# Will this change to a Trainium2 kernel pass its check?

The kernel runs 3 model parts in a row (gemma, jetmoe, whisper) on the 8 cores of one Trainium2 chip. It is written with Tile and Bass and kept as a source tree under src/, which a build step joins into one file. The check builds it, runs it in the instruction-level simulator with the race detector on, and compares the outputs with a reference. The source before the change passes.

## The change

~~~diff
--- a/src/common/plan.py
+++ b/src/common/plan.py
@@ -132,7 +132,7 @@
         "self_pT": 6,
         "self_mix": 5,
         "memT": (0, 1),
-        "kv_beside_sums": (4, 1),
+        "kv_beside_sums": (1, 4),
         "kv": (2, 3, 4),
         "kv_last": (6, 7),
         "columns": (5, 6),
--- a/src/whisper/order.py
+++ b/src/whisper/order.py
@@ -28,16 +28,15 @@
 def first_keys(k, banks):
     k.kv_banks, k.psum = "kv_beside_sums", borrowed(banks)
     k.bg = Background(k, kv_units(k), reads)
-    k.bg.run("T00 T01 k_bias K00 T10 T11 K01 K10 K11")
+    k.bg.run("T00 T01 k_bias T10 T11")
     k.bg.settle()
     k.psum = k.map.bank
 def first_norm(k, meanwhile):
     ln1_normalize(k)
-    k.bg.run("T20 T21")
+    k.bg.run("K00 K01 T20 T21")
     k.bg.settle()
-    k.warm(2, 4)
     ln1_transpose(k)
-    k.bg.run("K20 K21")
+    k.bg.run("K10 K11")
     k.bg.settle()
     out = residual_columns(k)
     project_qkv(k, 0)
@@ -54,7 +53,7 @@
     self_scores(k, 0)
     self_scores(k, 1)
     evacuate_v(k)
-    run("T30 T31 M0")
+    run("K20 K21 T30")
     k.warm(1, 0)
     self_softmax(k, 0)
     self_softmax(k, 1)
@@ -62,27 +61,26 @@
     k.warm(1, 0)
     self_mix_o(k)
     gather_mix_o(k)
-    run("K30")
+    run("M0")
     self_transposes_c(k)
+    run("T31")
+    self_scores(k, 2)
     run("T40")
-    self_scores(k, 2)
-    run("T41")
     self_softmax(k, 2)
-    run("K31 T50")
+    run("K30 T41")
     self_mix_transpose(k, (2,))
     k.warm(1, 4)
     self_mix_c(k)
     gather_mix_c(k)
     row_tables(k)
     clear_middle_head(k)
-    run("T51 M2 K40")
-    k.bg.settle()
-    swap_k(k, 0, 4)
+    run("K31 T50 K40")
 def first_residual(k):
     run = k.bg.run
-    run("own K41")
+    run("own M2 T51")
+    swap_k(k, 0, 4)
     k.res1 = residual(k, "residual", k.xb, 4, 0, "res1")
-    o_projection(k, lambda: run("K50"), lambda: run("K51"))
+    o_projection(k, lambda: run("K41 K50"), lambda: run("K51"))
 def queries(k):
     bg = k.bg
     bg.run("norms M4 v_bias")
@@ -106,13 +104,13 @@
     swap_v(k, f, f + 1)
 def scores(k):
     cross_scores(k, 0)
-    cross_qc_tile(k)
     cross_softmax(k, 0)
     value(k, 2)
+    value(k, 3)
+    cross_qc_tile(k)
     cross_scores(k, 1)
     cross_softmax(k, 1)
     k.nc.scalar.preload_act_table_set("gelu_apprx_tanh_and_others")
-    value(k, 3)
     value(k, 4, load=False)
     cross_norm(k, 0)
     value(k, 5, load=False)
~~~

## Review

No result has been printed yet; the change reorders background units in src/whisper/order.py and swaps the banks of kv_beside_sums in src/common/plan.py. Which files does src/ hold, so that the definitions behind these names can be located?

~~~text
$ wc -l src/*
     1 src/NAME
   206 src/build.py
    52 src/common/arena.py
    25 src/common/constants.py
    32 src/common/context.py
   115 src/common/exchange.py
    15 src/common/handover.py
    50 src/common/matmul.py
    58 src/common/norms.py
    48 src/common/order.py
   156 src/common/plan.py
    24 src/common/registers.py
    56 src/common/ring.py
    36 src/common/spread.py
    19 src/common/steps.py
    68 src/common/stream.py
    25 src/common/topology.py
    22 src/common/types.py
    43 src/gemma/attention.py
    29 src/gemma/config.py
    28 src/gemma/down.py
    55 src/gemma/loads.py
    47 src/gemma/mlp.py
    42 src/gemma/oproj.py
   106 src/gemma/order_attention.py
    87 src/gemma/order_mlp.py
    75 src/gemma/plan.py
    74 src/gemma/qkv.py
    71 src/jetmoe/combine.py
    65 src/jetmoe/config.py
    54 src/jetmoe/dispatch.py
   116 src/jetmoe/down.py
    30 src/jetmoe/loads.py
   114 src/jetmoe/order.py
    95 src/jetmoe/overflow.py
    68 src/jetmoe/plan.py
    79 src/jetmoe/route.py
    85 src/jetmoe/routed.py
    61 src/jetmoe/shared.py
    17 src/main.py
   130 src/schedule.py
    59 src/whisper/columns.py
    25 src/whisper/config.py
   111 src/whisper/cross_attn.py
   100 src/whisper/cross_kv.py
    31 src/whisper/layer_norm.py
    38 src/whisper/loads.py
    98 src/whisper/mlp.py
   147 src/whisper/order.py
   104 src/whisper/plan.py
    73 src/whisper/prologue.py
    61 src/whisper/self_attn.py
  3426 total
~~~

The listing shows src/whisper/order.py with 147 lines and src/common/plan.py with 156 lines, both touched by the change. What does the whisper order do before and after the moved units in lines 1 to 76?

~~~text
$ cat -n src/whisper/order.py | sed -n '1,76p'
1	from src.common.order import Background, look_back
2	from src.common.spread import feature_columns
3	from src.common.types import P
4	from src.whisper.columns import co_projection, o_projection, residual
5	from src.whisper.config import NK
6	from src.whisper.cross_attn import (
7	    cross_mix, cross_norm, cross_out, cross_q, cross_q_tiles, cross_qc_tile, cross_scores, cross_softmax,
8	    cross_spread, cross_transpose, fold_cq, spread_cq, swap_cq,
9	)
10	from src.whisper.cross_kv import borrowed, kv_units, reads, swap_k, swap_v
11	from src.whisper.layer_norm import ln1_normalize, ln1_transpose
12	from src.whisper.loads import late_loads
13	from src.whisper.mlp import (
14	    down, exchange_partials, final_residual, fold_up, gather_output, mlp, reduce_columns, store,
15	)
16	from src.whisper.prologue import clear_middle_head, constants, core_registers, qkv_bias, residual_columns, row_tables
17	from src.whisper.self_attn import (
18	    evacuate_qk, evacuate_v, gather_mix_c, gather_mix_o, project_qkv, self_mix_c, self_mix_o, self_mix_transpose,
19	    self_scores, self_softmax, self_transposes, self_transposes_c, swap_c,
20	)
21	def before_x(k):
22	    k.nc.scalar.preload_act_table_set("natural_log_exp_and_others")
23	    constants(k)
24	    core_registers(k)
25	def spread_vectors(k):
26	    feature_columns(k, k.rowsA, k.lnA, k.map.bank("ln_rows", [P, NK, 2]))()
27	    qkv_bias(k)
28	def first_keys(k, banks):
29	    k.kv_banks, k.psum = "kv_beside_sums", borrowed(banks)
30	    k.bg = Background(k, kv_units(k), reads)
31	    k.bg.run("T00 T01 k_bias K00 T10 T11 K01 K10 K11")
32	    k.bg.settle()
33	    k.psum = k.map.bank
34	def first_norm(k, meanwhile):
35	    ln1_normalize(k)
36	    k.bg.run("T20 T21")
37	    k.bg.settle()
38	    k.warm(2, 4)
39	    ln1_transpose(k)
40	    k.bg.run("K20 K21")
41	    k.bg.settle()
42	    out = residual_columns(k)
43	    project_qkv(k, 0)
44	    project_qkv(k, 1)
45	    out()
46	    evacuate_qk(k)
47	    swap_c(k)
48	    project_qkv(k, 2)
49	    meanwhile()
50	    k.kv_banks = "kv"
51	def self_attention(k):
52	    run, k.bg.loads = k.bg.run, late_loads(k)
53	    self_transposes(k)
54	    self_scores(k, 0)
55	    self_scores(k, 1)
56	    evacuate_v(k)
57	    run("T30 T31 M0")
58	    k.warm(1, 0)
59	    self_softmax(k, 0)
60	    self_softmax(k, 1)
61	    self_mix_transpose(k, (0, 1))
62	    k.warm(1, 0)
63	    self_mix_o(k)
64	    gather_mix_o(k)
65	    run("K30")
66	    self_transposes_c(k)
67	    run("T40")
68	    self_scores(k, 2)
69	    run("T41")
70	    self_softmax(k, 2)
71	    run("K31 T50")
72	    self_mix_transpose(k, (2,))
73	    k.warm(1, 4)
74	    self_mix_c(k)
75	    gather_mix_c(k)
76	    row_tables(k)
~~~

The listing shows src/whisper/cross_kv.py with 100 lines, the likely home of the background units. What do the T and K units read and write, and which banks do they take?

~~~text
$ cat -n src/whisper/cross_kv.py | sed -n '1,80p'
1	from itertools import count
2	from src.common.matmul import accumulate, affine, copy, turn
3	from src.common.types import ACT, ALU, BF16, DVE, F32, P, ts
4	from src.whisper.config import HF, NF, NK
5	from src.whisper.prologue import vector_units
6	def borrowed(tiles):
7	    def place(what, shape, dtype, turn):
8	        bank, (p, *dims) = tiles[turn % len(tiles)][:], shape
9	        bank = bank if dtype == F32 else bank.bitcast(dtype)
10	        if len(dims) == 1:
11	            return bank[0:p, 0 : dims[0]]
12	        return bank[0:p, 0 : dims[0] * dims[1]].rearrange("p (a c) -> p a c", a=dims[0])
13	    return place
14	def transpose(k, f, half):
15	    def unit():
16	        pt = k.psum("memT", [P, 5, P], BF16, half)
17	        k.last = turn(k.nc, k.const.ident, [(pt[:, a, :], k.mem[f][:, 5 * half + a :: NK]) for a in range(5)])
18	        dst = k.memT[:, 5 * half : 5 * half + 5, ts(f, P)]
19	        return lambda: copy(k.nc, (DVE, ACT)[half], dst, pt[:])
20	    return unit
21	def k_heads(k, f, n, bank):
22	    cell = {}
23	    dst, bias = k.kn[:, HF * n + 128 * f : HF * n + 128 * f + 128], k.b_ckf[:, n : n + 1]
24	    cols = slice(192 * n, 192 * n + 128)
25	    def multiply(half):
26	        pairs = [(k.w_ck[half][:, a, cols], k.memT[:, 5 * half + a, ts(f, P)]) for a in range(5)]
27	        k.last = accumulate(k.nc, cell["ps"][:], pairs, first=half == 0, last=half == 1)
28	    def first():
29	        cell["ps"] = bank([P, P])
30	        multiply(0)
31	    def second():
32	        multiply(1)
33	        ps = cell["ps"]
34	        if n == 0:
35	            return lambda: k.nc.vector.tensor_scalar(out=dst, in0=ps[:], scalar1=bias, scalar2=None, op0=ALU.add)
36	        return lambda: affine(k.nc, ACT, dst, ps[:], 1.0, bias)
37	    def whole():
38	        first()
39	        return second()
40	    return first, second, whole
41	def k_middle(k, f, bank):
42	    def unit():
43	        ps = bank([P, P])
44	        for a in range(NK):
45	            for b in range(2):
46	                k.nc.tensor.matmul(
47	                    ps[64 * b : 64 * b + 64, :], lhsT=k.w_ck[a // 5][:, a % 5, 128:192],
48	                    rhs=k.memT[:, a, ts(f + b, P)], start=a == 0, stop=a == NK - 1,
49	                )
50	        def out():
51	            for b in range(2):
52	                half = slice(64 * b, 64 * b + 64)
53	                affine(k.nc, ACT, k.kco[0:64, ts(f + b, P)], ps[half, :], 1.0, k.b_ckf[half, 2:3])
54	        return out
55	    return unit
56	def v_frames(k, f, bank):
57	    cell = {}
58	    def pairs(half):
59	        return [(k.memT[:, 5 * half + a, ts(f, P)], k.w_cv[half][:, a, :]) for a in range(5)]
60	    def first():
61	        cell["ps"] = bank([P, 320])
62	        k.last = accumulate(k.nc, cell["ps"][:], pairs(0), last=False)
63	    def second():
64	        ps = cell["ps"]
65	        k.last = accumulate(k.nc, ps[:], pairs(1), first=False)
66	        return lambda: k.nc.vector.tensor_tensor(out=k.vn[:, f, :], in0=ps[:], in1=k.b_cvb[:], op=ALU.add)
67	    return first, second
68	def reads(name, pending):
69	    return pending[0] == "T" and name[0] != "T" and pending[1] == name[1]
70	def kv_units(k):
71	    turns = count()
72	    def bank(shape):
73	        return k.psum(k.kv_banks, shape, F32, next(turns))
74	    units = vector_units(k, bank)
75	    for f in range(NF):
76	        v = v_frames(k, f, bank)
77	        for n in range(2):
78	            units[f"T{f}{n}"] = transpose(k, f, n)
79	            for part, unit in zip(("a", "b", ""), k_heads(k, f, n, bank)):
80	                units[f"K{f}{n}{part}"] = unit
~~~

The listing shows src/common/plan.py with 156 lines, and the change edits its kv_beside_sums entry. Which other whisper tags share banks 1 and 4?

~~~text
$ cat -n src/common/plan.py | sed -n '80,156p'
80	PLAN = {"all": _ALL, "gemma": _GEMMA, "jetmoe": _JETMOE, "whisper": _WHISPER}
81	BANKS = {
82	    "gemma": {
83	        "xT": (0, 1, 6),
84	        "k": 2,
85	        "v": 3,
86	        "q": (4, 5),
87	        "rot": 7,
88	        "scores": 6,
89	        "pT": 1,
90	        "mix": 7,
91	        "g_a2": 0,
92	        "g_m2": 2,
93	        "y": (2, 3),
94	        "row_y": 1,
95	        "row_x": 7,
96	        "row_z": 0,
97	        "sum_y": 0,
98	        "sum_x": 6,
99	        "sum_z": 0,
100	        "x1T": 0,
101	        "r2": 6,
102	        "w_gate": (4, 2),
103	        "w_up": (5, 3),
104	        "w_gate_section": (0, 2, 4),
105	        "w_up_section": (1, 3, 5),
106	        "y2": (6, 7),
107	    },
108	    "jetmoe": {
109	        "route": 5,
110	        "weigh": 4,
111	        "all": tuple(range(N_BANKS)),
112	        "x_turned": (6, 0),
113	        "shared": (0, 0, 6, 0),
114	        "shared_turned": (6, 7),
115	        "shared_rows": (6, 7),
116	        "gathered": (1, 2, 3, 4, 5, 7),
117	        "dense": (1, 2, 3, 6),
118	        "cut": ({"vector": 0, "scalar": 1}, {"vector": 2, "scalar": 3}, {"vector": 4}, {"scalar": 5}),
119	        "turned": ((6, 7), (6, 7), (6, 7), (6, 7)),
120	        "sums": ({"vector": 0, "scalar": 1}, {"vector": 2, "scalar": 3}, {"vector": 2}, {"scalar": 3}),
121	    },
122	    "whisper": {
123	        "ln_rows": 5,
124	        "b_qkv": 4,
125	        "hT": (7, 5),
126	        "x_own": 4,
127	        "qk": 6,
128	        "v": 7,
129	        "qkT": 5,
130	        "qkcT": 7,
131	        "self_scores": (6, 5, 7),
132	        "self_pT": 6,
133	        "self_mix": 5,
134	        "memT": (0, 1),
135	        "kv_beside_sums": (4, 1),
136	        "kv": (2, 3, 4),
137	        "kv_last": (6, 7),
138	        "columns": (5, 6),
139	        "gram": 7,
140	        "cq_rows": 0,
141	        "cq_gb": 5,
142	        "cq": 7,
143	        "cqT": 7,
144	        "cqcT": 5,
145	        "cross_scores": (0, 3),
146	        "cross_pT": (0, 1, 3, 4),
147	        "norm": 0,
148	        "cross_mix": (2, 5),
149	        "upgb": 4,
150	        "x2T": 7,
151	        "up": (0, 1, 2, 3, 4),
152	        "spread3": 6,
153	        "down": (7, 5, 0),
154	        "reduce": 4,
155	    },
156	}
~~~

plan.py lines 134 to 136 show memT at banks 0 and 1, kv_beside_sums at 4 and 1, kv at 2, 3, 4; b_qkv and x_own also hold 4. What do the settle and run rules do in src/common/order.py?

~~~text
$ cat -n src/common/order.py | sed -n '1,48p'
1	from concourse import mybir
2	from src.common.types import P
3	def run(steps, count=None):
4	    while count is None or count > 0:
5	        try:
6	            next(steps)
7	        except StopIteration:
8	            return
9	        if count is not None:
10	            count -= 1
11	def start_after(tc, what, earlier, reason="keep bulk loads out of the exchange's way"):
12	    data = mybir.DependencyInfo(mybir.DependencyClass.Sync, mybir.DependencyReason.DATA)
13	    tc.add_manual_dep(what, earlier.ins.name, data, reason=reason)
14	def ignore(tc, later, earlier, reason):
15	    for one in earlier:
16	        tc.declare_no_dep(later.ins, one.ins, reason=reason)
17	def look_back(nc, tiles):
18	    nc.sync.keepalive_nop([nc.sync.lower_ap(tile[:]) for tile in tiles])
19	WIDTH = 512
20	def make_zeros(k, region):
21	    zeros = k.map.tile(region, "zeros", [P, WIDTH])
22	    k.nc.vector.memset(zeros[:], 0.0)
23	    return zeros
24	class Warm:
25	    def __init__(self, k, zeros, place=None):
26	        self.k, self.zeros = k, zeros
27	        self.place = place or (lambda bank: k.map.bank(bank, [P, WIDTH]))
28	    def __call__(self, count, bank):
29	        out, zeros = self.place(bank), self.zeros
30	        for _ in range(count):
31	            self.k.nc.tensor.matmul(out[:], zeros[:, 0:P], zeros[:], start=True, stop=True)
32	class Background:
33	    def __init__(self, k, units, needs):
34	        self.k, self.units, self.needs = k, units, needs
35	        self.evacuate, self.pending = None, ""
36	        self.loads = []
37	    def run(self, names, load=True):
38	        for name in names.split():
39	            assert not self.pending or not self.needs(name, self.pending), (name, self.pending)
40	            after = self.units.pop(name)()
41	            self.settle()
42	            self.evacuate, self.pending = after, name
43	            if self.loads and load:
44	                self.k.stream.behind([self.loads.pop(0)], self.k.last)
45	    def settle(self):
46	        if self.evacuate:
47	            self.evacuate()
48	        self.evacuate, self.pending = None, ""
~~~

order.py lines 37 to 48 show that run asserts the T pairing, emits the unit, then settles the previous one. cross_kv.py calls vector_units. How many turns do k_bias, own, norms and v_bias take, and which tiles do they write?

~~~text
$ cat -n src/whisper/prologue.py | sed -n '1,73p'
1	import concourse.bass as bass
2	from src.common.constants import select
3	from src.common.matmul import copy, product, turn
4	from src.common.registers import by_core
5	from src.common.spread import feature_columns, gather_columns, spread_row
6	from src.common.types import ACT, ALU, AX, BF16, DVE, P, PE
7	from src.whisper.config import CW, EPS, HF, MASKED, NA, NB, NK, T, TC
8	def core_registers(k):
9	    values = dict(
10	        o_at=lambda r: 32 * (r % 2), c_at=lambda r: 128 - 128 * (r % 2), col0=lambda r: CW * r,
11	        k_at=lambda r: HF * (r % 2), t_at=lambda r: TC * (r % 2),
12	    )
13	    for name, value in by_core(k, PE, k.nc.tensor, values).items():
14	        setattr(k, name, value)
15	def constants(k):
16	    nc = k.nc
17	    nc.gpsimd.memset(k.mask[:], 0.0)
18	    select(nc, k.mask[:], ALU.is_ge, MASKED, 0, 1, -1)
19	    nc.vector.memset(k.second[:, 0:1], 0.0)
20	    nc.vector.memset(k.second[:, 1:2], 1.0)
21	    nc.vector.memset(k.eps[:], EPS)
22	    for t in (k.QA, k.QB, k.QC):
23	        nc.vector.memset(t[:], 0.0)
24	    with nc.allow_low_precision("sums of one 1 and zeros"):
25	        by_row = k.const.ident[:].rearrange("p (r s) -> p s r", s=16)
26	        nc.vector.tensor_reduce(out=k.every16[:], in_=by_row, axis=AX, op=ALU.add)
27	def clear_middle_head(k):
28	    for t in (k.kco, k.kcr):
29	        k.nc.gpsimd.memset(t[64:128, :], 0.0)
30	def row_tables(k):
31	    nc = k.nc
32	    nc.gpsimd.memset(k.sel[:], 1.0)
33	    nc.gpsimd.memset(k.tok[:], 0.0)
34	    nc.gpsimd.memset(k.tokC[:], 0.0)
35	    for j, n in enumerate((NA, NB)):
36	        select(nc, k.sel[:, j, 0:64], ALU.is_ge, 0.0, n - 1, -1, 0)
37	        select(nc, k.sel[:, j, 64:128], ALU.is_ge, 0.0, -n, 1, 0)
38	        cols = k.tok[:, j, 0:NA] if j == 0 else k.tok[:, j, NA:T]
39	        select(nc, cols, ALU.not_equal, 1.0, 0, 1, -1)
40	        select(nc, cols, ALU.not_equal, 1.0, -n, 1, -1)
41	    select(nc, k.tokC[:], ALU.not_equal, 1.0, -2 * NB, 1, -1)
42	def qkv_bias(k):
43	    ps = k.map.bank("b_qkv", [T, 3, CW])
44	    spread_row(k, ps[:], k.b_qkv[:])
45	    copy(k.nc, ACT, k.b_qkvb[:], ps[:])
46	def own_columns(k, m):
47	    return bass.ds(k.col0 + m, CW // 2, 2)
48	def residual_columns(k):
49	    pt = k.map.bank("x_own", [80, 2, T], BF16)
50	    turn(k.nc, k.const.ident, [(pt[:, m, :], k.x[:, own_columns(k, m)]) for m in range(2)])
51	    return lambda: copy(k.nc, DVE, k.xb[:], pt[:])
52	def vector_units(k, bank):
53	    nc = k.nc
54	    def k_bias():
55	        ps = bank([P, 3])
56	        for n in range(2):
57	            gather_columns(k, ps[:, n : n + 1], k.b_ck[:, 192 * n : 192 * n + 128])
58	        for lo in (0, 64):
59	            gather_columns(k, ps[lo : lo + 64, 2:3], k.b_ck[:, 128:192])
60	        return lambda: copy(nc, DVE, k.b_ckf[:], ps[:])
61	    def norms():
62	        return feature_columns(k, k.rowsB, k.lnB, bank([P, NK, 4]))
63	    def own():
64	        ps = bank([80, 2, 7])
65	        for m in range(2):
66	            product(nc, ps[:, m, 0:4], k.rowsB[:, own_columns(k, m)], k.const.ident[:4, :4])
67	            gather_columns(k, ps[:, m, 4:7], k.rowsO[:, m::2])
68	        return lambda: copy(nc, DVE, k.own[:], ps[:])
69	    def v_bias():
70	        ps = bank([P, 320])
71	        spread_row(k, ps[:], k.b_cv[:])
72	        return lambda: copy(nc, ACT, k.b_cvb[:], ps[:])
73	    return dict(k_bias=k_bias, norms=norms, own=own, v_bias=v_bias)
~~~

prologue.py lines 54 to 72 show each vector unit taking one turn. New hazard: order.py emits T10 before settling k_bias; borrowed takes tiles by turn, k_bias at turn 0 and T10 at half 0, hence the same tile. The turn order makes K00, K01, K10, K11 take banks 4, 1, 4, 1 during first_norm. How does src/common/arena.py place a bank and free the former tile in it?

~~~text
$ cat -n src/common/arena.py | sed -n '1,52p'
1	from src.common.plan import BANKS, BANK_BYTES, N_BANKS, PLAN, SBUF_BYTES
2	from src.common.types import BF16, F32, I32
3	_BYTES = {BF16: 2, F32: 4, I32: 4}
4	_ALIGN = 32
5	def bytes_of(shape, dtype):
6	    size = _BYTES[dtype]
7	    for n in shape[1:]:
8	        size *= n
9	    return -(-size // _ALIGN) * _ALIGN
10	class Arena:
11	    def __init__(self, sbuf, psum):
12	        self.sbuf, self.psum = sbuf, psum
13	        self.claims = {}
14	        self.names = set()
15	        self.bank_tiles = 0
16	    def claim(self, layer, region):
17	        key = layer, region
18	        if key not in self.claims:
19	            start, size = PLAN[layer][region]
20	            assert start % _ALIGN == 0 and start + size <= SBUF_BYTES, key
21	            for other, (lo, hi, _) in self.claims.items():
22	                assert start + size <= lo or hi <= start, f"{key} lies on {other}, which is not free"
23	            self.claims[key] = [start, start + size, 0]
24	        return self.claims[key]
25	    def tile(self, layer, region, name, shape, dtype):
26	        claim, size = self.claim(layer, region), bytes_of(shape, dtype)
27	        start, end, used = claim
28	        assert start + used + size <= end, f"{layer} {region}: no room for {name}, {used} + {size} of {end - start}"
29	        assert (layer, name) not in self.names, f"two tiles of {layer} are named {name}"
30	        self.names.add((layer, name))
31	        claim[2] += size
32	        return self.sbuf.tile(list(shape), dtype, name=f"{layer}_{name}", offset=start + used)
33	    def bank(self, layer, bank, shape, dtype, name):
34	        assert 0 <= bank and bank + -(-bytes_of(shape, dtype) // BANK_BYTES) <= N_BANKS
35	        self.bank_tiles += 1
36	        return self.psum.tile(list(shape), dtype, name=f"{layer}_{name}_{self.bank_tiles}", offset=bank * BANK_BYTES)
37	class Space:
38	    def __init__(self, arena, layer):
39	        self.arena, self.layer = arena, layer
40	    def tile(self, region, name, shape, dtype=BF16):
41	        return self.arena.tile(self.layer, region, name, shape, dtype)
42	    def tiles(self, region, specs):
43	        return {name: self.tile(region, name, *spec) for name, *spec in specs}
44	    def free(self, *regions):
45	        for region in regions:
46	            del self.arena.claims[self.layer, region]
47	    def banks(self, what):
48	        return BANKS[self.layer][what]
49	    def bank(self, what, shape, dtype=F32, turn=0):
50	        bank = BANKS[self.layer].get(what, what)
51	        bank = bank[turn % len(bank)] if isinstance(bank, tuple) else bank
52	        return self.arena.bank(self.layer, bank, shape, dtype, what)
~~~

arena.py lines 33 to 52 show each bank call making a tile at bank times 2048 with no check of its former tenant, so ordering rests with Tile. New hazard: T30 stays pending in bank 0 when k.warm(1, 0) places a tile there. What does Tile do with a tile placed at an offset over a live one?

~~~text
$ grep -rnE 'offset=.*(overlap|live|wait|release|earlier)|(overlap|live|earlier) tile.*|same (bytes|offset|place)|placed (at|over)' docs
(library or docs, not printed)
~~~

The docs grep pointed to docs/trainium-docs/programming-models/02-tile.md, lines 48 and 62, on hand-placed overlapping tiles whose first write waits for tiles written earlier, and on a deadlock message. Does line 48 to 66 let an older tile be read after a newer overlapping one was written?

~~~text
$ cat -n docs/trainium-docs/programming-models/02-tile.md | sed -n '44,70p'
(library or docs, not printed)
~~~

02-tile.md line 48 says the first write on shared bytes waits for the last use of the earlier tile, so warm(1, 0) must wait for the T30 copy emitted later at run("M0"). Does src/ keep program order per engine by manual_schedule or priorities, or let the scheduler advance that copy?

~~~text
$ grep -rnE 'manual_schedule|priority|TileContext|psum_pool|tile_pool|sbuf_pool|scheduler|reuse_waits' src
src/main.py:10:    with tc.sbuf_pool(name="sbuf", bufs=1) as sbuf, tc.psum_pool(name="psum", bufs=1) as psum:
src/main.py:16:        with tc.manual_schedule():
~~~

The grep shows src/main.py line 16 entering tc.manual_schedule(), around the whole program likely. Does that mode keep emission order per engine, so that an earlier warm waiting for a later copy stops the build? Which lines in 02-tile.md describe manual_schedule and the deadlock report?

~~~text
$ grep -rnE 'manual_schedule|[Dd]eadlock' docs/trainium-docs/programming-models/02-tile.md
(library or docs, not printed)
~~~

02-tile.md line 184 says that inside manual_schedule without engines= every engine issues in its own written order, and line 206 that the compile stops as a deadlock where an instruction waits for a pool slot and the one instruction to free it comes later on that same engine. Do self_mix_transpose and self_mix_o in self_attn.py put a vector instruction fed by tensor ahead of the T30 copy, closing the cycle with warm?

~~~text
$ cat -n src/whisper/self_attn.py | sed -n '1,61p'
1	import concourse.bass as bass
2	from src.common.exchange import slots
3	from src.common.matmul import accumulate, copy, product, turn, turn_out
4	from src.common.norms import divide_rows, exponentials, negative_max
5	from src.common.types import ACT, ALU, BF16, DVE, P
6	from src.whisper.config import CW, NK, SCALE, T
7	def project_qkv(k, n):
8	    if n == 0:
9	        k.qk_ps = k.map.bank("qk", [T, 2, CW])
10	        k.v_ps = k.map.bank("v", [T, CW])
11	    ps = k.v_ps[:] if n == 2 else k.qk_ps[:, n, :]
12	    accumulate(k.nc, ps, [(k.hT[:, a, :], k.w_qkv[n][:, a, :]) for a in range(NK)])
13	def evacuate_qk(k):
14	    k.nc.vector.tensor_tensor(out=k.qk[:], in0=k.qk_ps[:], in1=k.b_qkvb[:, 0:2, :], op=ALU.add)
15	def evacuate_v(k):
16	    k.nc.vector.tensor_tensor(out=k.v[:], in0=k.v_ps[:], in1=k.b_qkvb[:, 2, :], op=ALU.add)
17	def self_transposes(k):
18	    turn_out(k, "qkT", DVE, k.qkT[:], [k.qk[:, n, bass.ds(k.o_at, 128)] for n in range(2)])
19	def self_transposes_c(k):
20	    ptc = k.map.bank("qkcT", [64, 2, T], BF16)
21	    for n in range(2):
22	        moves = [(ptc[0:32, n, :], k.qk[:, n, bass.ds(k.c_at, 32)]), (ptc[32:64, n, :], k.qkc_in[:, n, :])]
23	        turn(k.nc, k.const.ident, moves)
24	    copy(k.nc, DVE, k.qkcT[:], ptc[:])
25	def self_scores(k, h):
26	    nc = k.nc
27	    k.s_ps = k.s_ps if h else []
28	    k.s_ps.append(k.map.bank("self_scores", [T, T], turn=h))
29	    if h == 2:
30	        q, kk = k.qkcT[:, 0, :], k.qkcT[:, 1, :]
31	    else:
32	        p = slice(64 * h, 64 * h + 64)
33	        q, kk = k.qkT[p, 0, :], k.qkT[p, 1, :]
34	    s, hh = k.s_ps[h][:], slice(h, h + 1)
35	    accumulate(nc, s, [(k.const.ident[:T, :T], k.mask[:]), (q, kk)])
36	    negative_max(nc, k.s_nm[:, hh], k.s_mx[:, hh], s, SCALE)
37	def self_softmax(k, h):
38	    hh = slice(h, h + 1)
39	    exponentials(k.nc, k.sP[:, h, :], k.s_ps[h][:], k.s_nm[:, hh], SCALE, k.s_sum[:, hh])
40	    divide_rows(k.nc, k.sP[:, h, :], k.s_sum[:, hh], k.s_rl[:, hh])
41	def self_mix_transpose(k, heads):
42	    turn_out(k, "self_pT", DVE, k.sPT[len(heads) == 1][:], [k.sP[:, h, :] for h in heads])
43	def self_mix_o(k):
44	    mo = k.map.bank("self_mix", [P, 2, T])
45	    for j in range(2):
46	        product(k.nc, mo[:, j, :], k.v[:, bass.ds(k.o_at, 128)], k.sPT[0][:, j, :])
47	    copy(k.nc, DVE, k.mixO[0:64, :], mo[0:64, 0, :])
48	    copy(k.nc, ACT, k.mixO[64:128, :], mo[64:128, 1, :])
49	def self_mix_c(k):
50	    mc = k.map.bank("self_mix", [32, T])
51	    product(k.nc, mc[:, :], k.v[:, bass.ds(k.c_at, 32)], k.sPT[1][:, 0, :])
52	    copy(k.nc, DVE, k.mixC[:], mc[:])
53	def gather_mix_o(k):
54	    k.ex.everyone(k.MO[:], k.mixO[:], **slots(1)).wait()
55	def gather_mix_c(k):
56	    k.ex.everyone(k.MC[:], k.mixC[:], repeat="R (s q) t -> S (R s) q t", sizes=dict(s=16, q=2)).wait()
57	def swap_c(k):
58	    def moves(par):
59	        at = (128, 0)[par]
60	        return [(1, [(k.qkc_in[:, n, :], k.qk[:, n, at : at + 32])]) for n in range(2)]
61	    k.ex.swap(moves).wait()
~~~

self_attn.py lines 41 to 48 put a vector copy of tensor results, from self_mix_transpose and self_mix_o, ahead of the T30 copy, so those lines close the cycle with warm in written order. A second fault, T10 overwriting k_bias in its borrowed tile, is also found. Does the check stop on the cycle before any value is compared?

## Verdict

1. Changed: order.py line 57 becomes run("K20 K21 T30"), and T31 moves behind M0. Background.run (common/order.py lines 38 to 42) settles a unit only when the next is emitted.
2. Before: T31 followed T30, so T30's copy was written before k.warm(1, 0).
3. Now T30 is pending at k.warm(1, 0). T30 (half 0) holds memT bank 0 (plan.py line 134); warm places its tile in bank 0 (arena.py lines 49 to 52). 02-tile.md line 48 makes warm's first write await T30's last use, the vector copy written only at run("M0"). main.py line 16 enters manual_schedule without engines=, so each engine keeps its own written order (line 184). Tensor stops at warm; self_mix_transpose and its vector copy (self_attn.py lines 41 to 47) stand behind it and ahead of T30's copy. This is a cycle.
4. Second fault: T10 now follows k_bias directly. Both take borrowed tile 0 (cross_kv.py lines 8, 16, 72), and T10 overwrites it before the b_ckf copy. This would likely give wrong values if the kernel ran.
5. Banks (1, 4): k_bias takes turn 0 and K00 to K11 take 4, 1, 4, 1, each settled before reuse by T21 or x_own. That hazard is closed.
6. The cycle weighs most.

Forecast: deadlock.

## The check

~~~text
tile_stack_gemma_jetmoe_whisper_b.py: 50 modules, 3269 lines
E   concourse.bass_interp.DeadlockException: Deadlock detected!
E   Tile whisper_0_133_8412 (needed by I-8413, InstMatmult from src/common/order.py:31) is waiting for a slot of tag 'offset=0 bytes=2048 bufs=1 align_bytes=32' of pool 'psum' (bufs=1); all of that tag's slots are held by whisper_memT_132_8404.
E   If the tiles on a line above must be live at the same time, raise bufs= for their tag or give some of them another tag.
E   If tiles on the same bytes must be live at the same time, give one of them other bytes, for example with offset= or a larger ring window.
Core 0 deadlocked waiting for tile slot whisper_0_133_8412 (space=PSUM, bytes=262144, tag=Some("offset=0 bytes=2048 bufs=1 align_bytes=32_psum_98")) in I-8413
(cores stuck: [0]; every core's waits and its program are in check.log)
1 failed
~~~

## Finding the cause

The output shows I-8413, a matmul from src/common/order.py:31, waiting for the PSUM slot of whisper_memT_132_8404 at offset 0. The patch settles T30 before the warm products, and also parts k_bias from T10, which share borrowed tile 0. Does the check pass with both orders changed?

The message names whisper_0_133, the tile of k.warm(1, 0), waiting for the slot at offset 0 held by whisper_memT_132, the tile of T30. Background.run copies a unit out only after emitting the next one (common/order.py lines 38 to 42). The changed run("K20 K21 T30") ends on T30, so its copy is written at run("M0"), behind both warm products on bank 0 and behind the vector copy of self_mix_transpose, whose transposes follow the first warm product on the tensor engine. Emitting T30 before K21 settles T30 first and leaves K21 pending in bank 2 (turn 6). A second fault sits in "k_bias T10": both use borrowed tile 0 and T10 is emitted before the copy to b_ckf. With T11 between them, in borrowed tile 1, the bias is copied first.

~~~diff
--- a/src/whisper/order.py
+++ b/src/whisper/order.py
@@ -28,7 +28,7 @@
 def first_keys(k, banks):
     k.kv_banks, k.psum = "kv_beside_sums", borrowed(banks)
     k.bg = Background(k, kv_units(k), reads)
-    k.bg.run("T00 T01 k_bias T10 T11")
+    k.bg.run("T00 T01 k_bias T11 T10")
     k.bg.settle()
     k.psum = k.map.bank
 def first_norm(k, meanwhile):
@@ -53,7 +53,7 @@
     self_scores(k, 0)
     self_scores(k, 1)
     evacuate_v(k)
-    run("K20 K21 T30")
+    run("K20 T30 K21")
     k.warm(1, 0)
     self_softmax(k, 0)
     self_softmax(k, 1)
~~~

The build should now order the warm product behind the T30 copy and finish, and the simulated run should then likely pass, with b_ckf holding the true bias. The remaining doubt is the earlier position of the late loads on sync, whose order was not read completely.

~~~text
tile_stack_gemma_jetmoe_whisper_b.py: 50 modules, 3269 lines
Relative error of output 0 in the simulator: 7.878e-03
Relative error of output 1 in the simulator: 8.921e-03
Relative error of output 2 in the simulator: 1.002e-02
1 passed
~~~

The fix was run again with one part left out at a time (lines of the changed kernel):
- src/whisper/order.py:31: needed; without it: E   AssertionError: relative error 6.096367e-02 > 2e-2 in output 2
- src/whisper/order.py:56: needed; without it: E   concourse.bass_interp.DeadlockException: Deadlock detected!

## Why

Background.run in src/common/order.py emits the next unit before it writes the previous unit's copy. The changed src/whisper/order.py ended a run on T30, whose memT tile lies in PSUM bank 0; k.warm(1, 0) then placed its tile there, and T30's vector copy was written at run("M0"), behind the vector copy of self_mix_transpose, whose transposes stand behind that warm product. The build stopped with the warm matmul waiting for the slot held by whisper_memT_132; the message prints no more of the cycle. With line 56 alone unrepaired, a deadlock returned. T10, emitted before the copy to b_ckf, overwrote k_bias's borrowed tile; with line 31 alone unrepaired, output 2 had relative error 6.1e-2. The check passed here with the copies of T30 and k_bias both written before their banks' next writes, and failed with either written after.

Read before the verdict: src/whisper/order.py:1-76, src/whisper/cross_kv.py:1-80, src/common/plan.py:80-156, src/common/order.py:1-48, src/whisper/prologue.py:1-73, src/common/arena.py:1-52, docs/trainium-docs/programming-models/02-tile.md:44-70, src/whisper/self_attn.py:1-61.
